# Will this change to a Trainium2 kernel pass its check?

The kernel runs 3 model parts in a row (pe, gru, lumina) on the 8 cores of one Trainium2 chip. It is written with Tile and Bass and kept as a source tree under src/, which a build step joins into one file. The check builds it, runs it in the instruction-level simulator with the race detector on, and compares the outputs with a reference. The source before the change passes.

## The change

~~~diff
--- a/src/pe/attention.py
+++ b/src/pe/attention.py
@@ -81,11 +81,11 @@
     v = nc.vector
     s.fm.wait(v, 5)
     s.fm.up(v.tensor_reduce(out=t["fm"][:, 5:6], in_=t["fm"][:, 0:5], axis=AX.X, op=ALU.min))
-    warm(nc, a, t, 5)
+    warm(nc, a, t, 7)
     s.fm.wait(nc.tensor, 6)
     s.ex.wait(nc.tensor, PER * len(BLOCKS))
     s.fl.up(nc.tensor.matmul(a.bank(0, 128, rows=slice(0, 1)), lhsT=t["fm"][:, 5:6], rhs=k.ident32[:, :], start=True, stop=True))
-    warm(nc, a, t, 4)
+    warm(nc, a, t, 6)
 def report(nc, a, t, s):
     v = nc.vector
     s.fl.wait(v, 1)
--- a/src/pe/back.py
+++ b/src/pe/back.py
@@ -42,7 +42,8 @@
         for own in "eg":
             ln_m.rstd(nc, t, k, s, own)
         s.pj.wait(nc.sync, 1)
-        tk["w_down"] = load.down(nc, t, ins, stream, 0) + tk["w_down"]
+        late = load.down(nc, t, ins, stream, 1)
+        tk["w_down"] = load.down(nc, t, ins, stream, 0) + late
         s.pj.wait(nc.sync, 3)
         tk |= l_load.projections(nc, t, ins, stream)
         close(nc, a, s, done, "dve act pe pool", [(s.mv, ["modv", 3])], most=s.h2)
--- a/src/pe/front.py
+++ b/src/pe/front.py
@@ -7,14 +7,14 @@
 def names(op, *numbers):
     return " ".join(f"{op}{n}" for n in numbers)
 LAST = attention.PER * len(attention.BLOCKS)
-PE = """H14 T0 H3 c0 c1 H3 T1 H3 c2 H3 T2 B K0 T3 Q0 c3 c4 c5 T4 x0 V0 T5 V1 T6 K1 T7 T8 y0 K2 T9 x1 k0 q0
+PE = """H14 T0 H4 c0 H3 T1 H3 c1 H2 T2 c2 B K0 T3 Q0 c3 T4 x0 V0 c4 T5 V1 c5 T6 K1 T7 T8 y0 K2 T9 x1 k0 q0
         x2 K3 V2a x3 V2b k1 k2 k3 s0 Q1a V3a s1 s2 w0 Q1b s3 w1 V3b y1 q1 s4 w2 V4 w3 s5 w4 s6 w5 Q2a s7 s8 w6 Q2b
         s9 w7 s10 w8 y2 s11 w9 s12 w10 q2 s13 w11
         """ + " ".join(f"s{n + 2} w{n}" for n in range(12, LAST - 2)) + f" w{LAST - 2} w{LAST - 1}"
-ACT = "T0 c0 c1 T1 c2 W T2 B K0 T3 Q0 c3 c4 c5 T4 V0 T5 V1 T6 K1 T7 T8 K2 T9 K3 V2 e0 e1 e2 Q1 e3 V3 e4 V4 e5 e6 e7 Q2 " + names("e", *range(8, LAST))
-DVE = """S0 G0 N0 S1 G1 S2 N1 G2 A W N2 S3 G3 S4 N3 G4 x0 S5 N4 G5 X0 S6 N5 G6 S7 N6 G7 S8 N7 G8 S9 N8 G9 y0 N9
-         x1 Y0 x2 X1 k0 x3 X2 q0 X3 Z0 k1 k2 k3 y1 q1 Y1 Z1 f0 d0 f1 y2 f2 Y2 Z2 q2 f3 d1 f4 f5 d2 f6 f7 d3 d4"""
-POOL = "R0 D0 D1 R1 D2 R2 D3 D4 R3 D5 R4 R5 R6 R7 R8 R9"
+ACT = "T0 c0 T1 c1 W T2 c2 B K0 T3 Q0 c3 T4 V0 c4 T5 V1 c5 T6 K1 T7 T8 K2 T9 K3 V2 e0 e1 e2 Q1 e3 V3 e4 V4 e5 e6 e7 Q2 " + names("e", *range(8, LAST))
+DVE = """S0 G0 N0 S1 G1 S2 N1 G2 A W N2 S3 G3 S4 N3 G4 S5 x0 N4 G5 S6 X0 N5 G6 S7 N6 G7 S8 N7 G8 S9 N8 G9 y0 x1 N9
+         Y0 x2 X1 k0 x3 X2 q0 X3 Z0 k1 k2 k3 y1 q1 Y1 Z1 f0 d0 f1 y2 f2 Y2 Z2 q2 f3 d1 f4 f5 d2 f6 f7 d3 d4"""
+POOL = "R0 D0 R1 D1 R2 D2 R3 D3 R4 D4 R5 D5 R6 R7 R8 R9"
 TURNS = Turns(pe=PE, act=ACT, dve=DVE)
 UNIT = {"K": 0, "Q": 1, "k": 0, "q": 1, "x": 0, "y": 1, "X": 0, "Y": 1}
 def section(tc, a, t, k, ins, stream):
@@ -104,17 +104,16 @@
         load.tables(nc, t, ins, stream, tk, nc.scalar, 1)
         tk.update(load.second(nc, t, s, ins, stream, tk))
         tk.update(l_load.modulation(nc, t, ins, stream))
-        tk.update(load.rows(nc, t, ins, stream))
         s.bz.up(nc.gpsimd.memset(t["bvrow"][:, :], 0.0))
         pool(POOL)
         pe(PE)
         act(ACT)
         dve(DVE)
         attention.report(nc, a, t, s)
-        s.vv.wait(nc.sync, 5)
-        s.ro.wait(nc.sync, 7)
+        s.pv.wait(nc.sync, 5)
+        s.pj.wait(nc.sync, 7)
         tk["w_mod"].append(l_load.w_mod(nc, t, ins, stream, 2))
-        tk["w_down"] = load.down(nc, t, ins, stream, 1)
+        tk.update(load.rows(nc, t, ins, stream))
         close(nc, a, s, done, "dve act pe pool", [(s.fg, ["flag", "send"])])
     return tk
 
--- a/src/pe/ln_m.py
+++ b/src/pe/ln_m.py
@@ -79,7 +79,9 @@
         for j in range(2, 4) if on_act else range(2):
             for f in range(2):
                 scale(nc, t, s, eng, 4 * f + j, t["h2T"][:, 4 * f + j, 96:160], a.bank_bf(3 - j // 2, 64, at=128 * (j % 2) + 64 * f))
-def prepare(nc, t, s):
+def prepare(nc, t, s, stream, tk):
+    for ticket in tk["bc"] + tk["bc_e"]:
+        stream.need(nc.vector, ticket)
     for own in "ge":
         s.bb.up(nc.vector.tensor_tensor(out=t["bb_" + own][:, :], in0=bc(t, own, "ls_m"), in1=bc(t, own, "b_down"), op=ALU.mult))
 def residual(nc, t, s):
--- a/src/pe/load.py
+++ b/src/pe/load.py
@@ -16,12 +16,13 @@
     k["gb"] = [stream.load(act, t["gb_a"][:, j, :], ins[name].rearrange("(p j) -> p j", j=8)) for j, name in enumerate(("pe_g_a", "pe_b_a"))]
     k["b"] = [stream.load(act, t["braw"][:, j, :], ins[name][:].partition_broadcast(1)) for j, name in enumerate(("pe_b_q", "pe_b_k", "pe_b_v"))]
     return k
-def own_rows(nc, t, ins, pid):
+def own_rows(nc, t, ins):
+    pid = nc.gpsimd.partition_id()
     g = ins["pe_x"][c.FIRST :, :].rearrange("(t s) d -> t s d", t=c.STEPS)
     for s in range(c.STEPS):
-        nc.sync.dma_start(out=t["xo_g"][16 * s : 16 * s + 16, :], in_=g[s, bass.ds(pid * 16, 16), :])
+        nc.gpsimd.dma_start(out=t["xo_g"][16 * s : 16 * s + 16, :], in_=g[s, bass.ds(pid * 16, 16), :])
     for n in range(2):
-        nc.sync.dma_start(out=t["xo_e"][64 * n : 64 * n + 64, :], in_=ins["pe_x"][bass.ds(pid * 64, 64), 512 * n : 512 * n + 512])
+        nc.gpsimd.dma_start(out=t["xo_e"][64 * n : 64 * n + 64, :], in_=ins["pe_x"][bass.ds(pid * 64, 64), 512 * n : 512 * n + 512])
 def tables(nc, t, ins, stream, tk, queue, j):
     tk["cs"] += rope.load(stream, queue, ins[("pe_cos", "pe_sin")[j]], t["csrow"], j, ((0, 4), (512, 4), (1024, 2)))
 def second(nc, t, s, ins, stream, tk):
--- a/src/pe/mlp_section.py
+++ b/src/pe/mlp_section.py
@@ -37,7 +37,7 @@
             mlp.gelu(nc, a, t, s, m)
         tables.duplicate(nc, t, s, stream, tk)
         s.gm.up(nc.vector.memset(t["gh0"][:, :], 0.0))
-        ln_m.prepare(nc, t, s)
+        ln_m.prepare(nc, t, s, stream, tk)
         ln_m.residual(nc, t, s)
         bound.squares(nc, t, s, stream, tk)
         tables.store(nc, a, t, s)
--- a/src/schedule.py
+++ b/src/schedule.py
@@ -33,16 +33,15 @@
     def before_mix():
         tk = front.section(tc, a, t, k, ins, stream)
         tc.no_sync_barrier()
-        pid = nc.sync.partition_id()
-        load.own_rows(nc, t, ins, pid)
+        load.own_rows(nc, t, ins)
         attention_true_max.again(tc, a, t, k)
-        return tk, pid
-    tk, pid = exchange.scatter(tc, [(t["recv"][:, :, :], t["send"][:, :, :])], body=before_mix)
+        return tk
+    tk = exchange.scatter(tc, [(t["recv"][:, :, :], t["send"][:, :, :])], body=before_mix)
     back.section(tc, a, t, k, ins, stream, tk)
     every = mod.gather(tc, t)
     mlp_section.section(tc, a, t, k, ins, stream, tk, every)
     tc.no_sync_barrier()
-    pid_act = nc.scalar.partition_id()
+    pid, pid_act = nc.sync.partition_id(), nc.scalar.partition_id()
     y0, y1 = pe_out.buffers(nc), gru_out.buffer(nc)
     to_first(tc, pe_out.sends_g(t, y0[0]), [y0[0][:, :]], "y0")
     tc.no_sync_barrier()
~~~

## Review

The diff rewrites the turn strings and the sync-queue waits in src/pe/front.py. This look follows from its hunk at line 7: what do the turn names c, x, X, S and T do, and to which engines do vv, ro, pv and pj belong?

~~~text
$ cat -n src/pe/front.py | sed -n '1,80p'
1	from src.common.sems import Sems, close
2	from src.common.turns import Turns, steps
3	from src.common.warm import warm
4	from src.lumina import load as l_load
5	from src.lumina import mod
6	from src.pe import attention, attention_true_max, ln_a, load, proj, qkv
7	def names(op, *numbers):
8	    return " ".join(f"{op}{n}" for n in numbers)
9	LAST = attention.PER * len(attention.BLOCKS)
10	PE = """H14 T0 H3 c0 c1 H3 T1 H3 c2 H3 T2 B K0 T3 Q0 c3 c4 c5 T4 x0 V0 T5 V1 T6 K1 T7 T8 y0 K2 T9 x1 k0 q0
11	        x2 K3 V2a x3 V2b k1 k2 k3 s0 Q1a V3a s1 s2 w0 Q1b s3 w1 V3b y1 q1 s4 w2 V4 w3 s5 w4 s6 w5 Q2a s7 s8 w6 Q2b
12	        s9 w7 s10 w8 y2 s11 w9 s12 w10 q2 s13 w11
13	        """ + " ".join(f"s{n + 2} w{n}" for n in range(12, LAST - 2)) + f" w{LAST - 2} w{LAST - 1}"
14	ACT = "T0 c0 c1 T1 c2 W T2 B K0 T3 Q0 c3 c4 c5 T4 V0 T5 V1 T6 K1 T7 T8 K2 T9 K3 V2 e0 e1 e2 Q1 e3 V3 e4 V4 e5 e6 e7 Q2 " + names("e", *range(8, LAST))
15	DVE = """S0 G0 N0 S1 G1 S2 N1 G2 A W N2 S3 G3 S4 N3 G4 x0 S5 N4 G5 X0 S6 N5 G6 S7 N6 G7 S8 N7 G8 S9 N8 G9 y0 N9
16	         x1 Y0 x2 X1 k0 x3 X2 q0 X3 Z0 k1 k2 k3 y1 q1 Y1 Z1 f0 d0 f1 y2 f2 Y2 Z2 q2 f3 d1 f4 f5 d2 f6 f7 d3 d4"""
17	POOL = "R0 D0 D1 R1 D2 R2 D3 D4 R3 D5 R4 R5 R6 R7 R8 R9"
18	TURNS = Turns(pe=PE, act=ACT, dve=DVE)
19	UNIT = {"K": 0, "Q": 1, "k": 0, "q": 1, "x": 0, "y": 1, "X": 0, "Y": 1}
20	def section(tc, a, t, k, ins, stream):
21	    nc, tk = tc.nc, {}
22	    s = Sems(tc, "pf", own="ws fg fin", pe="bm tr ct pj rt nr pv st2 po fl qt", act="be ht cs qb vv ex ln qs",
23	             dve="vec st ag hr t1 qc ro sq nk kb bd cl fm rc nd wo", pool="ve rs cd bz")
24	    def pe(order):
25	        for op, i, part in steps(order):
26	            m = 2 * i + UNIT.get(op, 0)
27	            if op == "M":
28	                mod.turn_cond(nc, a, t, k, s, stream, tk)
29	            elif op == "T":
30	                ln_a.transpose(nc, a, t, k, s, i)
31	            elif op == "B":
32	                ln_a.biases(nc, a, t, s, stream, tk)
33	            elif op == "H":
34	                warm(nc, a, t, i, 7)
35	            elif op in "xy":
36	                qkv.norms(nc, a, t, k, s, TURNS, m)
37	            elif op == "c":
38	                qkv.table_block(nc, a, t, k, s, i)
39	            elif op == "V":
40	                qkv.values(nc, a, t, s, i, part)
41	            elif op in "KQ":
42	                qkv.project(nc, a, t, s, TURNS, m, part)
43	            elif op in "sw":
44	                (attention.scores if op == "s" else attention.weigh)(nc, a, t, s, TURNS, i)
45	            else:
46	                qkv.rotate(nc, a, t, k, s, TURNS, m)
47	    def act(order):
48	        for op, i, _ in steps(order):
49	            if op == "W":
50	                ln_a.scale_weights(nc, t, s, stream, tk, nc.scalar, range(4))
51	            elif op == "T":
52	                ln_a.evacuate(nc, a, t, s, i)
53	            elif op == "B":
54	                ln_a.store_biases(nc, a, t, s)
55	            elif op == "c":
56	                qkv.store_block(nc, a, t, s, i)
57	            elif op == "V":
58	                qkv.store_values(nc, a, t, s, i)
59	            elif op == "e":
60	                attention.exponentials(nc, a, t, s, i)
61	            else:
62	                qkv.add_bias(nc, a, t, s, TURNS, 2 * i + UNIT[op])
63	    def dve(order):
64	        for op, i, _ in steps(order):
65	            m = 2 * i + UNIT.get(op, 0)
66	            if op == "S":
67	                ln_a.stats(nc, t, s, stream, tk, i)
68	            elif op == "G":
69	                ln_a.aggregate(nc, t, s, i)
70	            elif op == "N":
71	                ln_a.normalize(nc, t, s, i)
72	            elif op == "A":
73	                ln_a.gain(nc, t, s, stream, tk)
74	            elif op == "W":
75	                ln_a.scale_weights(nc, t, s, stream, tk, nc.vector, range(4, 8))
76	            elif op in "xy":
77	                qkv.square(nc, t, s, TURNS, m)
78	            elif op in "XY":
79	                qkv.maximum(nc, a, t, s, TURNS, m)
80	            elif op == "Z":
~~~

Lines 22 to 80 map the turns: c is qkv.table_block on PE and qkv.store_block on ACT, x is qkv.norms on PE and qkv.square on DVE, and vv belongs to ACT, ro to DVE, pv and pj to PE; their increments are not in these lines. Following the hunk at line 104 of the same file: what runs on sync and what is POOL's D?

~~~text
$ cat -n src/pe/front.py | sed -n '80,121p'
80	            elif op == "Z":
81	                qkv.bound(nc, t, s, TURNS, i)
82	            elif op == "d":
83	                attention.divide(nc, a, t, k, s, i)
84	            elif op == "f":
85	                proj.fold_scale(nc, t, s, stream, tk, i)
86	            else:
87	                qkv.combine(nc, a, t, s, TURNS, m)
88	    def pool(order):
89	        for op, i, _ in steps(order):
90	            if op == "R":
91	                ln_a.rstd(nc, t, k, s, i)
92	            else:
93	                qkv.duplicate(nc, t, s, stream, tk, i)
94	    done = {}
95	    a.used.clear()
96	    attention_true_max.expect_to_skip(tc)
97	    with tc.tile_critical(name="pe_front", done=done):
98	        tk.update(l_load.cond(nc, t, ins, stream))
99	        tk.update(load.first(nc, t, ins, stream))
100	        load.tables(nc, t, ins, stream, tk, nc.gpsimd, 0)
101	        pe("H6 M")
102	        mod.silu(nc, a, t, s)
103	        nc.scalar.preload_act_table_set("natural_log_exp_and_others")
104	        load.tables(nc, t, ins, stream, tk, nc.scalar, 1)
105	        tk.update(load.second(nc, t, s, ins, stream, tk))
106	        tk.update(l_load.modulation(nc, t, ins, stream))
107	        tk.update(load.rows(nc, t, ins, stream))
108	        s.bz.up(nc.gpsimd.memset(t["bvrow"][:, :], 0.0))
109	        pool(POOL)
110	        pe(PE)
111	        act(ACT)
112	        dve(DVE)
113	        attention.report(nc, a, t, s)
114	        s.vv.wait(nc.sync, 5)
115	        s.ro.wait(nc.sync, 7)
116	        tk["w_mod"].append(l_load.w_mod(nc, t, ins, stream, 2))
117	        tk["w_down"] = load.down(nc, t, ins, stream, 1)
118	        close(nc, a, s, done, "dve act pe pool", [(s.fg, ["flag", "send"])])
119	    return tk
~~~

Lines 107 to 117 show load.rows queued before the turns, and load.down 1 queued on sync behind vv 5 and ro 7; the change queues rows and w_mod 2 behind pv 5 and pj 7. POOL's D is qkv.duplicate, whose wait was not in those lines. Following the load.rows, load.down and own_rows names of the diff: which queue, tile and ticket does each use?

~~~text
$ cat -n src/pe/load.py | sed -n '1,62p'
1	from concourse import bass
2	from src.common import rope
3	from src.pe import config as c
4	VECS = (("pe_g_m", 0, 8), ("pe_b_m", 8, 8), ("pe_b_up", 16, 32))
5	BC = ("pe_ls_a", "pe_ls_m", "pe_b_down")
6	def first(nc, t, ins, stream):
7	    k = {"w": [], "cs": []}
8	    sp, act = nc.sync, nc.scalar
9	    x = ins["pe_x"].rearrange("(n p) d -> p n d", p=128)
10	    weights = {1: (1, "pe_w_k"), 2: (0, "pe_w_q"), 3: (2, "pe_w_v")}
11	    for i in range(c.TILES):
12	        k["x", i] = stream.load(sp, t["x"][:, i, :], x[:, i, :])
13	        if i in weights:
14	            m, name = weights[i]
15	            k["w"].append(stream.load(sp, t["wraw"][:, m, :, :], ins[name].rearrange("(p j) n -> p j n", j=8)))
16	    k["gb"] = [stream.load(act, t["gb_a"][:, j, :], ins[name].rearrange("(p j) -> p j", j=8)) for j, name in enumerate(("pe_g_a", "pe_b_a"))]
17	    k["b"] = [stream.load(act, t["braw"][:, j, :], ins[name][:].partition_broadcast(1)) for j, name in enumerate(("pe_b_q", "pe_b_k", "pe_b_v"))]
18	    return k
19	def own_rows(nc, t, ins, pid):
20	    g = ins["pe_x"][c.FIRST :, :].rearrange("(t s) d -> t s d", t=c.STEPS)
21	    for s in range(c.STEPS):
22	        nc.sync.dma_start(out=t["xo_g"][16 * s : 16 * s + 16, :], in_=g[s, bass.ds(pid * 16, 16), :])
23	    for n in range(2):
24	        nc.sync.dma_start(out=t["xo_e"][64 * n : 64 * n + 64, :], in_=ins["pe_x"][bass.ds(pid * 64, 64), 512 * n : 512 * n + 512])
25	def tables(nc, t, ins, stream, tk, queue, j):
26	    tk["cs"] += rope.load(stream, queue, ins[("pe_cos", "pe_sin")[j]], t["csrow"], j, ((0, 4), (512, 4), (1024, 2)))
27	def second(nc, t, s, ins, stream, tk):
28	    k = {}
29	    for ticket in tk["w"] + tk["cs"] + tk["gb"] + tk["b"]:
30	        stream.need(nc.sync, ticket)
31	    k["vec"] = [stream.load(nc.sync, t["vrow"][row : row + n, :], ins[name].rearrange("(c p) -> c p", p=128)) for name, row, n in VECS]
32	    k["ls_a"] = row(nc, t, ins, stream, 0)
33	    w_o, w_up = (ins[n].rearrange("(c p) n -> p c n", p=128) for n in ("pe_w_o", "pe_w_up"))
34	    k["w_o"] = [stream.load(nc.sync, t["w_o"][:, 4 * m : 4 * m + 4, :], w_o[:, 4 * m : 4 * m + 4, :]) for m in range(2)]
35	    for half in range(2):
36	        k["w_up", half] = [stream.load(nc.sync, t[f"w_up{half}"][:, 2 * m : 2 * m + 2, :], w_up[:, 2 * m : 2 * m + 2, 2048 * half : 2048 * half + 2048]) for m in range(4)]
37	    k["b_o"] = stream.load(nc.sync, t["b_o"][:, :], ins["pe_b_o"][:].partition_broadcast(1))
38	    s.hr.wait(nc.sync, c.TILES)
39	    return k
40	def row(nc, t, ins, stream, j):
41	    return stream.load(nc.sync, t["bc_g"][:, j, :], ins[BC[j]][:].partition_broadcast(128))
42	def rows(nc, t, ins, stream):
43	    k = {"bc": [row(nc, t, ins, stream, j) for j in (1, 2)], "bc_e": []}
44	    for n in range(2):
45	        for ticket in k["bc"]:
46	            stream.need(nc.sync, ticket)
47	        k["bc_e"].append(stream.load(nc.sync, t["bc_e"][64 * n : 64 * n + 64, :, :], t["bc_g"][64 * n : 64 * n + 64, 1:3, 512 * n : 512 * n + 512]))
48	    return k
49	def down(nc, t, ins, stream, part):
50	    w = ins["pe_w_down"].rearrange("(c p) n -> p c n", p=128)
51	    return [stream.load(nc.sync, t["w_down"][:, 4 * m : 4 * m + 4, :], w[:, 4 * m : 4 * m + 4, :]) for m in range(4 * part, 4 * part + 4)]
~~~

Lines 29 to 51 show rows loading bc_g on sync, then copying bc_g into bc_e after stream.need; own_rows writes xo_g and xo_e without a stream ticket. Hazards so far: late readers of bc_g and bc_e, late w_down, and shared memory of these tiles. Outside own_rows, lines 6 to 51 use stream: how do tickets and need work in src/common/stream.py?

~~~text
$ cat -n src/common/stream.py | sed -n '1,60p'
1	DEPTH = 12
2	class Stream:
3	    def __init__(self, tc):
4	        self.tc = tc
5	        self.rings = {}
6	        self.seen = {}
7	    def load(self, queue, out, in_):
8	        key = str(queue.engine)
9	        if key not in self.rings:
10	            self.rings[key] = [0, [self.tc.alloc_semaphore(f"load_{key.split('.')[-1]}_{i}") for i in range(DEPTH)]]
11	        ring = self.rings[key]
12	        turn, sem = ring[0] // DEPTH, ring[1][ring[0] % DEPTH]
13	        if turn:
14	            queue.wait_ge(sem, 16 * turn)
15	        queue.dma_start(out=out, in_=in_).then_inc(sem, 16)
16	        ring[0] += 1
17	        return sem, 16 * (turn + 1)
18	    def need(self, engine, ticket):
19	        sem, value = ticket
20	        key = (str(engine.engine), sem.num)
21	        if value > self.seen.get(key, 0):
22	            engine.wait_ge(sem, value)
23	            self.seen[key] = value
~~~

Lines 7 to 23 show a per-queue ring of DEPTH 12 whose reused semaphore first awaits its older load on the same queue, and need, which skips a value already awaited. Following the names moved by the diff: which lines read bc_g, bc_e, xo_g, xo_e, bb_ and w_down, and where are those tiles placed?

~~~text
$ grep -rnE 'bc_[ge]|"bc|bc\(t|"bc_|xo_|"bb_|\.bb\.|w_down|own_rows|"w_mod"|partition_id|\.fm\.|\.pj\.|\.pv\.|[^a-z]pid' src
src/main.py:6:    return cols | vecs | {"gru_h0": (MESH, None), "lumina_w_down": (MESH, None)}
src/pe/proj.py:5:def bc(t, own, name):
src/pe/proj.py:7:    return t["bc_" + own][0 : OWN[own], i + 1 if own == "g" else i, :]
src/pe/proj.py:13:    s.wo.up(nc.vector.tensor_tensor(out=t["w_o"][:, ch, :], in0=t["w_o"][:, ch, :], in1=t["bc_g"][:, 0, :], op=ALU.mult))
src/pe/proj.py:17:    s.pp.up(nc.vector.tensor_tensor(out=t["lb_o"][:, :], in0=t["bc_g"][0:1, 0, :], in1=t["b_o"][:, :], op=ALU.mult))
src/pe/proj.py:23:        pe.matmul(place(a, own, n), lhsT=k.ident[0:m, 0:m], rhs=t["xo_" + own][:, cols], start=True, stop=False, skip_group_check=True)
src/pe/proj.py:36:    s.pj.up(last)
src/pe/mlp.py:27:        stream.need(nc.tensor, tk["w_down"][m // 4])
src/pe/mlp.py:28:        last = nc.tensor.matmul(a.bank(2 + n, rows=slice(0, 96)), lhsT=t["hid"][:, m, 0:96], rhs=t["w_down"][:, m, 512 * n : 512 * n + 512], start=i == 0, stop=i == M - 1)
src/pe/mlp.py:32:        last = nc.tensor.matmul(a.bank(6, rows=slice(64 * n, 64 * n + 64)), lhsT=t["hid"][:, i, 96:160], rhs=t["w_down"][:, i, 512 * n : 512 * n + 512], start=i == 0, stop=i == M - 1)
src/pe/mlp.py:39:    tmp = t["bb_" + own][:, cols]
src/pe/mlp.py:40:    s.fy.up(nc.vector.tensor_tensor(out=tmp, in0=a.bank(2 + n if own == "g" else 6, rows=rows), in1=bc(t, own, "ls_m")[:, cols], op=ALU.mult))
src/pe/front.py:116:        tk["w_mod"].append(l_load.w_mod(nc, t, ins, stream, 2))
src/pe/front.py:117:        tk["w_down"] = load.down(nc, t, ins, stream, 1)
src/pe/plan.py:12:    "w_down": ("A", 0, (128, 32, 1024), BF),
src/pe/plan.py:45:    "xo_g": ("D", 39936, (96, 1024), BF),
src/pe/plan.py:46:    "xo_e": ("D", 41984, (128, 512), BF),
src/pe/plan.py:47:    "bc_g": ("D", 43008, (128, 3, 1024), BF),
src/pe/plan.py:49:    "bc_e": ("D", 53248, (128, 2, 512), BF),
src/pe/plan.py:57:    "bb_g": ("D", 19456, (96, 1024), F32),
src/pe/plan.py:58:    "bb_e": ("D", 23552, (128, 512), F32),
src/pe/ln_m.py:21:    s.pj.wait(nc.vector, READY[own, n])
src/pe/ln_m.py:34:    s.fm.up(norm.fold_mix(nc, a.bank(3, 2), k.mix2, mv(t, "e")))
src/pe/ln_m.py:36:    s.fm.wait(nc.vector, 1)
src/pe/ln_m.py:84:        s.bb.up(nc.vector.tensor_tensor(out=t["bb_" + own][:, :], in0=bc(t, own, "ls_m"), in1=bc(t, own, "b_down"), op=ALU.mult))
src/pe/ln_m.py:86:    s.bb.wait(nc.vector, 2)
src/pe/ln_m.py:88:        s.xm.up(nc.vector.tensor_tensor(out=t["xb_" + own][:, :], in0=t["xb_" + own][:, :], in1=t["bb_" + own][:, :], op=ALU.add))
src/pe/attention.py:65:    s.fm.up(v.tensor_reduce(out=t["fm"][:, b : b + 1], in_=cl, axis=AX.X, op=ALU.min))
src/pe/attention.py:82:    s.fm.wait(v, 5)
src/pe/attention.py:83:    s.fm.up(v.tensor_reduce(out=t["fm"][:, 5:6], in_=t["fm"][:, 0:5], axis=AX.X, op=ALU.min))
src/pe/attention.py:85:    s.fm.wait(nc.tensor, 6)
src/pe/attention.py:92:    s.fm.up(v.tensor_reduce(out=t["fm"][0:1, 6:7], in_=a.bank(0, 128, rows=slice(0, 1)), axis=AX.X, op=ALU.min))
src/pe/attention.py:93:    s.fm.wait(v, 7)
src/pe/mlp_section.py:14:        s.bb.wait(nc.sync, 2)
src/pe/back.py:44:        s.pj.wait(nc.sync, 1)
src/pe/back.py:45:        tk["w_down"] = load.down(nc, t, ins, stream, 0) + tk["w_down"]
src/pe/back.py:46:        s.pj.wait(nc.sync, 3)
src/pe/load.py:19:def own_rows(nc, t, ins, pid):
src/pe/load.py:22:        nc.sync.dma_start(out=t["xo_g"][16 * s : 16 * s + 16, :], in_=g[s, bass.ds(pid * 16, 16), :])
src/pe/load.py:24:        nc.sync.dma_start(out=t["xo_e"][64 * n : 64 * n + 64, :], in_=ins["pe_x"][bass.ds(pid * 64, 64), 512 * n : 512 * n + 512])
(75 lines in all)
~~~

The grep lists plan.py lines 12 to 58 as placements, with xo_g and xo_e next to bc_g and bc_e in region D and w_down in A, and readers in proj.py, mlp.py and ln_m.py. Overlap of bytes decides several hazards. This look follows that list: which tiles of src/pe/plan.py share the bytes of bc_g, bc_e, xo_g, xo_e and w_down?

~~~text
$ cat -n src/pe/plan.py | sed -n '1,78p'
1	from src.common.arena import BF, F32, I32
2	PLAN = {
3	    "x": ("A", 0, (128, 10, 1024), BF),
4	    "hT": ("A", 20480, (128, 8, 1280), BF),
5	    "wraw": ("A", 40960, (128, 3, 8, 128), BF),
6	    "wqkv": ("A", 47104, (128, 3, 8, 128), BF),
7	    "hrow0": ("A", 53248, (128, 1024), BF),
8	    "hrow1": ("A", 55296, (128, 1024), BF),
9	    "hrow2": ("D", 30720, (128, 1024), BF),
10	    "qk0": ("A", 57344, (128, 2, 1280), BF),
11	    "csrow": ("A", 62464, (128, 2, 10, 32), BF),
12	    "w_down": ("A", 0, (128, 32, 1024), BF),
13	    "w_up0": ("B", 0, (128, 8, 2048), BF),
14	    "w_up1": ("B", 32768, (128, 8, 2048), BF),
15	    "w_o": ("C", 0, (128, 8, 1024), BF),
16	    "vec": ("D", 3136, (128, 48), F32),
17	    "gain": ("D", 3328, (128, 8), F32),
18	    "gb_a": ("D", 3424, (128, 2, 8), BF),
19	    "mv": ("D", 3456, (128, 16, 2), F32),
20	    "rs": ("D", 3584, (128, 16), F32),
21	    "beff": ("D", 3648, (128, 4), F32),
22	    "raw": ("D", 3680, (128, 2, 12), F32),
23	    "ksm": ("D", 3360, (128, 16), F32),
24	    "fm": ("D", 3808, (128, 8), F32),
25	    "flag": ("D", 3840, (1, 1), I32),
26	    "fmx": ("D", 2912, (128, 2, 3), F32),
27	    "cosT": ("D", 4096, (128, 1280), BF),
28	    "sinT": ("D", 6656, (128, 1280), BF),
29	    "Q": ("D", 9216, (128, 1280), BF),
30	    "K": ("D", 11776, (128, 1280), BF),
31	    "csdup": ("D", 19456, (128, 2, 10, 128), BF),
32	    "V": ("D", 14336, (128, 10, 192), BF),
33	    "bvrow": ("D", 18176, (128, 128), BF),
34	    "braw": ("D", 28672, (1, 3, 128), BF),
35	    "sq0": ("D", 25600, (128, 512), BF),
36	    "sq1": ("D", 26624, (128, 512), BF),
37	    "rope_tmp": ("D", 32768, (128, 2, 512), BF),
38	    "PT": ("D", 19456, (128, 3, 1024), BF),
39	    "nmx": ("D", 27648, (128, 10, 2), BF),
40	    "nmT": ("D", 28160, (128, 256), BF),
41	    "rc": ("D", 30720, (128, 2, 256), F32),
42	    "cl": ("D", 61440, (128, 2, 256), F32),
43	    "send": ("D", 34816, (128, 8, 160), BF),
44	    "recv": ("D", 37376, (128, 8, 160), BF),
45	    "xo_g": ("D", 39936, (96, 1024), BF),
46	    "xo_e": ("D", 41984, (128, 512), BF),
47	    "bc_g": ("D", 43008, (128, 3, 1024), BF),
48	    "b_o": ("D", 49152, (1, 1024), BF),
49	    "bc_e": ("D", 53248, (128, 2, 512), BF),
50	    "xb_g": ("D", 55296, (96, 1024), F32),
51	    "xb_e": ("D", 59392, (128, 512), F32),
52	    "h2T": ("D", 61440, (128, 8, 160), BF),
53	    "ones": ("D", 64000, (128, 128), BF),
54	    "vrow": ("D", 64256, (48, 128), BF),
55	    "hid": ("D", 4096, (128, 32, 160), BF),
56	    "lb_o": ("D", 19456, (1, 1024), BF),
57	    "bb_g": ("D", 19456, (96, 1024), F32),
58	    "bb_e": ("D", 23552, (128, 512), F32),
59	    "h2_g": ("D", 25600, (96, 1024), BF),
60	    "h2_e": ("D", 27648, (128, 512), BF),
61	    "y_g": ("D", 28672, (96, 1024), BF),
62	    "y_e": ("D", 30720, (128, 512), BF),
63	}
~~~

The plan puts bc_g, bc_e, xo_g and xo_e in D from 39936 up, sharing no bytes with another PE tile, and w_down's upper half over the end of hT, wraw, wqkv, hrow0, hrow1, qk0 and csrow. The open turn hazards include c4 and c5 after V0 and V1, and D later on POOL. Following table_block, store_block, duplicate and the pj count: which banks and waits do they use in src/pe/qkv.py?

~~~text
$ cat -n src/pe/qkv.py | sed -n '1,80p'
1	from concourse import mybir
2	from src.common import rope
3	from src.pe import config as c
4	AF = mybir.ActivationFunctionType
5	ALU = mybir.AluOpType
6	AX = mybir.AxisListType
7	OPS = ("KQ", "kq", "xy", "XY")
8	BANK = (2, 3, 2, 3, 7, 6, 2)
9	TURN_BANK = (4, 5, 4, 7, 5, 6, 7)
10	BEFORE = {2: ("XY", 0), 3: ("XY", 1), 6: ("XY", 2)}
11	TURN_BEFORE = {2: ("kq", 0), 4: ("kq", 1), 6: ("XY", 4), 3: ("kq", 6), 5: ("XY", 5)}
12	V_BANK = 6
13	def unit(m):
14	    name = "Q" if m % 2 else "K"
15	    return (0 if m % 2 else 1), *c.GROUPS[name][m // 2], name
16	def group(name, row):
17	    return 2 * max(g for g, (at, _) in enumerate(c.GROUPS[name]) if at <= row) + (name == "Q")
18	def count(turns, engine, ops, m):
19	    return turns(engine, ops, ops[m % 2], m // 2)
20	def duplicate(nc, t, s, stream, tk, x):
21	    stream.need(nc.gpsimd, tk["cs"][x])
22	    j, _, w, tile = block(x)
23	    for h in range(2):
24	        last = rope.duplicate(nc, t["csrow"], t["csdup"], slice(tile, tile + w), j, h)
25	    s.cd.up(last)
26	def block(x):
27	    return x // 3, *((0, 4, 0), (512, 4, 4), (1024, 2, 8))[x % 3]
28	def table_block(nc, a, t, k, s, x):
29	    j, at, w, tile = block(x)
30	    s.cd.wait(nc.tensor, x + 1)
31	    s.cs.wait(nc.tensor, x - 1)
32	    for n in range(w):
33	        last = nc.tensor.transpose(a.bank_bf(4 + x % 2, 128, at=128 * n), t["csdup"][:, j, tile + n, :], k.ident)
34	    s.ct.up(last)
35	def store_block(nc, a, t, s, x):
36	    j, at, w, _ = block(x)
37	    s.ct.wait(nc.scalar, x + 1)
38	    out = t[("cosT", "sinT")[j]][:, at : at + 128 * w].rearrange("q (p n) -> q p n", n=w)
39	    s.cs.up(nc.scalar.copy(out, a.bank_bf(4 + x % 2, 128 * w).rearrange("q (n p) -> q p n", n=w)))
40	def freed(nc, s, turns, by):
41	    if by:
42	        ops, m = by
43	        (s.nk if ops == "XY" else s.t1).wait(nc.tensor, count(turns, "dve", ops, m))
44	def project(nc, a, t, s, turns, m, part=""):
45	    col, at, n, _ = unit(m)
46	    s.ws.wait(nc.tensor, 8)
47	    s.ht.wait(nc.tensor, (at + n) // 128)
48	    freed(nc, s, turns, BEFORE.get(m))
49	    s.vv.wait(nc.tensor, 5 if m == 5 else 0)
50	    for ch in range(4 if part == "b" else 0, 4 if part == "a" else c.K):
51	        last = nc.tensor.matmul(a.bank(BANK[m], n), lhsT=t["wqkv"][:, col, ch, :], rhs=t["hT"][:, ch, at : at + n], start=ch == 0, stop=ch == c.K - 1, skip_group_check=True)
52	    if part != "a":
53	        s.pj.up(last)
54	def add_bias(nc, a, t, s, turns, m):
55	    col, at, n, _ = unit(m)
56	    s.be.wait(nc.scalar, 1)
57	    s.pj.wait(nc.scalar, count(turns, "pe", "KQ", m))
58	    s.qb.up(nc.scalar.activation(t["qk0"][:, col, at : at + n], a.bank(BANK[m], n), AF.Identity, bias=t["beff"][:, col : col + 1]))
59	def rotate(nc, a, t, k, s, turns, m):
60	    col, at, n, _ = unit(m)
61	    s.qb.wait(nc.tensor, count(turns, "act", "KQ", m))
62	    s.cs.wait(nc.tensor, 6)
63	    freed(nc, s, turns, TURN_BEFORE.get(m))
64	    s.rt.up(nc.tensor.matmul(a.bank(TURN_BANK[m], n), lhsT=k.rot, rhs=t["qk0"][:, col, at : at + n], start=True, stop=True, skip_group_check=True))
65	def combine(nc, a, t, s, turns, m):
66	    col, at, n, name = unit(m)
67	    cols, turn = slice(at, at + n), count(turns, "dve", "kq", m)
68	    q, tmp = t["qk0"][:, col, cols], t["rope_tmp"][:, turn % 2, 0:n]
69	    s.cs.wait(nc.vector, 6)
70	    s.ro.wait(nc.vector, turn - 2)
71	    s.rt.wait(nc.vector, count(turns, "pe", "kq", m))
72	    s.t1.up(nc.vector.tensor_tensor(out=tmp, in0=a.bank(TURN_BANK[m], n), in1=t["sinT"][:, cols], op=ALU.mult))
73	    s.qc.up(nc.vector.tensor_tensor(out=q, in0=q, in1=t["cosT"][:, cols], op=ALU.mult))
74	    s.qc.wait(nc.vector, turn)
75	    s.ro.up(nc.vector.tensor_tensor(out=t[name][:, cols], in0=q, in1=tmp, op=ALU.add))
76	MARGIN = 1 + 1 / 64
77	K_ALL, Q_UNITS, OTHER, BIAS, LARGER = 4, 5, 8, 11, 14
78	def square(nc, t, s, turns, m):
79	    col, at, n, _ = unit(m)
80	    q = t["qk0"][:, col, at : at + n]
~~~

Lines 30 to 33 show table_block in bank 4 + x % 2, guarded by cs x - 1 and cd x + 1; lines 8 to 12 place projections in banks 2, 3, 7, 6 and rotations from bank 4 on. The change puts c4 behind x0 and V0 and c5 behind V1, so this look continues in the same file: which banks do norms and values write, and does either meet bank 4 of c4?

~~~text
$ cat -n src/pe/qkv.py | sed -n '80,140p'
80	    q = t["qk0"][:, col, at : at + n]
81	    s.qb.wait(nc.vector, count(turns, "act", "KQ", m))
82	    if m > 1:
83	        s.nr.wait(nc.vector, count(turns, "pe", "xy", m - 2))
84	    s.sq.up(nc.vector.tensor_tensor(out=t[f"sq{m % 2}"][:, 0:n], in0=q, in1=q, op=ALU.mult))
85	def norms(nc, a, t, k, s, turns, m):
86	    n = unit(m)[2]
87	    s.sq.wait(nc.tensor, count(turns, "dve", "xy", m))
88	    s.nr.up(nc.tensor.matmul(a.bank(BANK[m], n), lhsT=k.head_mean, rhs=t[f"sq{m % 2}"][:, 0:n], start=True, stop=True, skip_group_check=True))
89	def maximum(nc, a, t, s, turns, m):
90	    n, at = unit(m)[2], (Q_UNITS if m % 2 else 0) + m // 2
91	    s.nr.wait(nc.vector, count(turns, "pe", "xy", m))
92	    s.nk.up(nc.vector.tensor_reduce(out=t["ksm"][:, at : at + 1], in_=a.bank(BANK[m], n), axis=AX.X, op=ALU.max))
93	def bound(nc, t, s, turns, u):
94	    v, x = nc.vector, t["ksm"]
95	    s.nk.wait(v, count(turns, "dve", "XY", 2 * u + 1))
96	    step = lambda inst: s.kb.wait(v, s.kb.up(inst))
97	    first = K_ALL if u == 0 else Q_UNITS + u
98	    n = Q_UNITS + u + 1 - first
99	    if u == 0:
100	        s.nk.wait(v, max(count(turns, "dve", "XY", m) for m in (0, 2, 4, 6)))
101	        step(v.tensor_reduce(out=x[:, K_ALL : K_ALL + 1], in_=x[:, 0:K_ALL], axis=AX.X, op=ALU.max))
102	    for h in range(2):
103	        last = v.tensor_copy(x[64 * h : 64 * h + 64, OTHER : OTHER + n], x[64 - 64 * h : 128 - 64 * h, first : first + n])
104	    step(last)
105	    step(v.tensor_tensor(out=x[:, LARGER + 2 - n : LARGER + 2], in0=x[:, first : first + n], in1=x[:, OTHER : OTHER + n], op=ALU.max))
106	    s.bd.up(v.tensor_scalar(x[:, BIAS + u : BIAS + u + 1], x[:, LARGER + 1 : LARGER + 2], x[:, LARGER : LARGER + 1], -c.SCALE * c.HEAD / 2 * MARGIN, ALU.add, ALU.mult))
107	def values(nc, a, t, s, v, part=""):
108	    s.ws.wait(nc.tensor, 8)
109	    s.ht.wait(nc.tensor, 2 * v + 2)
110	    s.be.wait(nc.tensor, 1)
111	    s.vv.wait(nc.tensor, v)
112	    for i in {"": (0, 1), "a": (0,), "b": (1,)}[part]:
113	        ps = a.bank(V_BANK, 128, at=128 * i)
114	        for ch in range(c.K):
115	            nc.tensor.matmul(ps, lhsT=t["hT"][:, ch, 128 * (2 * v + i) : 128 * (2 * v + i) + 128], rhs=t["wqkv"][:, 2, ch, :], start=ch == 0, stop=False)
116	        last = nc.tensor.matmul(ps, lhsT=t["ones"][:, :], rhs=t["bvrow"][:, :], start=False, stop=True)
117	    if part != "a":
118	        s.pv.up(last)
119	def store_values(nc, a, t, s, v):
120	    s.pv.wait(nc.scalar, v + 1)
121	    out = t["V"][:, 2 * v : 2 * v + 2, :].rearrange("p n (x d) -> p n x d", x=3)[:, :, 0::2, :]
122	    s.vv.up(nc.scalar.copy(out, a.bank(V_BANK, 256).rearrange("p (n x d) -> p n x d", n=2, x=2)))
~~~

Norms use banks 2, 3, 6 and 7 (BANK, line 8) and values bank 6, so neither meets bank 4 of c4; the banks of T and B are still open. Line 118 raises pv after the hT matmuls of its own values block, while ro 7 followed qk0. Following the w_mod 2 line of the diff: where does w_mod lie, and who needs its ticket?

~~~text
$ grep -rnE 'w_mod|tk\["bc|def (scatter|again|warm|gather)|import bc|prepare\(|gpsimd\.(dma|partition|coll|wait|iota|load)|\("A", (2|3|4|5|6)[0-9]{4}' src
src/main.py:4:    cols = {n: (None, MESH) for n in ("pe_w_q", "pe_w_k", "pe_w_v", "lumina_w_mod", "lumina_w_q", "lumina_w_k", "lumina_w_v", "lumina_w_gate", "lumina_w_up")}
src/pe/proj.py:14:def prepare(nc, t, s, stream, tk):
src/pe/front.py:116:        tk["w_mod"].append(l_load.w_mod(nc, t, ins, stream, 2))
src/pe/attention_true_max.py:10:def again(tc, a, t, k):
src/pe/plan.py:4:    "hT": ("A", 20480, (128, 8, 1280), BF),
src/pe/plan.py:5:    "wraw": ("A", 40960, (128, 3, 8, 128), BF),
src/pe/plan.py:6:    "wqkv": ("A", 47104, (128, 3, 8, 128), BF),
src/pe/plan.py:7:    "hrow0": ("A", 53248, (128, 1024), BF),
src/pe/plan.py:8:    "hrow1": ("A", 55296, (128, 1024), BF),
src/pe/plan.py:10:    "qk0": ("A", 57344, (128, 2, 1280), BF),
src/pe/plan.py:11:    "csrow": ("A", 62464, (128, 2, 10, 32), BF),
src/pe/ln_m.py:82:def prepare(nc, t, s):
src/pe/mlp_section.py:40:        ln_m.prepare(nc, t, s)
src/pe/back.py:31:        proj.prepare(nc, t, s, stream, tk)
src/common/warm.py:1:def warm(nc, a, t, n, bank=7, times=4):
src/common/exchange.py:4:def scatter(tc, pairs, pattern="R p S f -> S p R f", body=nothing):
src/common/exchange.py:11:def gather(tc, recv, send, pattern="R p f -> S p R f", hold=False, body=nothing):
src/lumina/attention_true_max.py:8:def again(tc, a, t, k, flag):
src/lumina/plan.py:3:    "w_mod": ("A", 0, (128, 12, 1152), BF),
src/lumina/plan.py:31:    "lw_ob": ("A", 24576, (128, 4, 1536), BF),
src/lumina/plan.py:32:    "lw_gate": ("A", 36864, (128, 12, 512), BF),
src/lumina/plan.py:33:    "lw_up": ("A", 49152, (128, 12, 512), BF),
src/lumina/mod.py:15:        stream.need(nc.tensor, tk["w_mod"][ch // 4])
src/lumina/mod.py:17:            last = nc.tensor.matmul(a.bank(7, c.W, rows=slice(32 * n, 32 * n + 1)), lhsT=t["condb"][:, ch : ch + 1], rhs=t["w_mod"][:, ch, c.W * n : c.W * n + c.W], start=ch == 0, stop=False)
src/lumina/mod.py:29:def gather(tc, t):
src/lumina/load.py:8:    k["w_mod"] = [w_mod(nc, t, ins, stream, m) for m in range(2)]
src/lumina/load.py:10:def w_mod(nc, t, ins, stream, m):
src/lumina/load.py:11:    w = ins["lumina_w_mod"].rearrange("(c p) n -> p c n", p=128)
src/lumina/load.py:12:    return stream.load(nc.sync, t["w_mod"][:, 4 * m : 4 * m + 4, :], w[:, 4 * m : 4 * m + 4, :])
~~~

Lumina plan line 3 gives w_mod A 0 with 2304 bytes per row, so part 2 is 8 x 2304 = 18432 to 12 x 2304 = 27648, inside x and hT, not qk0; pv 5 and pj 7 follow the hT reads. The change moves c2 behind T2 and nearer B; following ln_a.transpose and ln_a.biases: which banks and waits do they use?

~~~text
$ cat -n src/pe/ln_a.py | sed -n '8,87p'
8	    s.vec.up(nc.vector.tensor_copy(t["gain"][:, :], t["gb_a"][:, 0, :]))
9	def biases(nc, a, t, s, stream, tk):
10	    pe = nc.tensor
11	    for ticket in [tk["gb"][1]] + tk["w"] + tk["b"]:
12	        stream.need(pe, ticket)
13	    b_a, one = t["gb_a"][:, 1, :], t["ones"][0:1, 0:1]
14	    for m in range(2):
15	        for ch in range(c.K):
16	            pe.matmul(a.bank(6, 1, at=m), lhsT=t["wraw"][:, m, ch, :], rhs=b_a[:, ch : ch + 1], start=ch == 0, stop=False)
17	        pe.matmul(a.bank(6, 1, at=m), lhsT=t["braw"][:, m, :], rhs=one, start=False, stop=True)
18	    row = a.bank(6, 128, rows=slice(0, 1), at=64)
19	    for ch in range(c.K):
20	        pe.matmul(row, lhsT=b_a[:, ch : ch + 1], rhs=t["wraw"][:, 2, ch, :], start=ch == 0, stop=False)
21	    s.bm.up(pe.matmul(row, lhsT=one, rhs=t["braw"][:, 2, :], start=False, stop=True))
22	def store_biases(nc, a, t, s):
23	    s.bm.wait(nc.scalar, 1)
24	    s.bz.wait(nc.scalar, 1)
25	    nc.scalar.copy(t["beff"][:, 0:2], a.bank(6, 2))
26	    s.be.up(nc.scalar.copy(t["bvrow"][0:1, :], a.bank(6, 128, rows=slice(0, 1), at=64)))
27	def scale_weights(nc, t, s, stream, tk, eng, chunks):
28	    s.vec.wait(eng, 1)
29	    for ticket in tk["w"]:
30	        stream.need(eng, ticket)
31	    for ch in chunks:
32	        out, w, g = t["wqkv"][:, :, ch, :], t["wraw"][:, :, ch, :], t["gain"][:, ch : ch + 1]
33	        if eng is nc.scalar:
34	            s.ws.up(eng.activation(out, w, AF.Copy, scale=g))
35	        else:
36	            s.ws.up(eng.tensor_scalar(out, w, g, None, ALU.mult))
37	def stats(nc, t, s, stream, tk, i):
38	    stream.need(nc.vector, tk["x", i])
39	    raw = t["raw"][:, i % 2, :]
40	    for j in range(2):
41	        s.st.up(nc.vector.bn_stats(out=raw[:, 6 * j : 6 * j + 6], in_=t["x"][:, i, 512 * j : 512 * j + 512]))
42	def aggregate(nc, t, s, i):
43	    s.st.wait(nc.vector, 2 * i + 2)
44	    s.ag.up(nc.vector.bn_aggr(out=t["mv"][:, i, :], in_=t["raw"][:, i % 2, :]))
45	def rstd(nc, t, k, s, i):
46	    s.ag.wait(nc.gpsimd, i + 1)
47	    s.rs.up(norm.rstd(nc, t["mv"][:, i, 1:2], t["rs"][:, i : i + 1], k.mhalf[:, 0:1], c.EPS, s.ve))
48	def normalize(nc, t, s, i):
49	    s.rs.wait(nc.vector, i + 1)
50	    s.tr.wait(nc.vector, i - 2)
51	    s.hr.up(norm.normalize(nc, t[f"hrow{i % 3}"][:, :], t["x"][:, i, :], t["mv"][:, i, 0:1], t["rs"][:, i : i + 1]))
52	def transpose(nc, a, t, k, s, i):
53	    s.hr.wait(nc.tensor, i + 1)
54	    s.ht.wait(nc.tensor, i - 1)
55	    ps, h = a.bank_bf(i % 2), t[f"hrow{i % 3}"]
56	    for ch in range(c.K):
57	        last = nc.tensor.transpose(ps[:, 128 * ch : 128 * ch + 128], h[:, ch :: c.K], k.ident)
58	    s.tr.up(last)
59	def evacuate(nc, a, t, s, i):
60	    s.tr.wait(nc.scalar, i + 1)
61	    ps = a.bank_bf(i % 2).rearrange("p (c r) -> p c r", c=c.K)
62	    s.ht.up(nc.scalar.copy(t["hT"][:, :, 128 * i : 128 * i + 128], ps))
~~~

ln_a transposes use banks 0 and 1 and the biases bank 6, so c2, c4 and c5 share no bank with T, B, V or x there. Open are, among others, the bc_g and bc_e readers and own_rows on gpsimd. The diff calls ln_m.prepare from mlp_section.section: which DVE instructions stand before it, who else waits on bb, and what does sync do?

~~~text
$ cat -n src/pe/mlp_section.py | sed -n '1,62p'
1	from src.common.sems import Sems, close
2	from src.gru import drive
3	from src.gru import load as gru_load
4	from src.lumina import bound, fold, mod, tables
5	from src.lumina import load as l_load
6	from src.pe import ln_m, mlp
7	def section(tc, a, t, k, ins, stream, tk, every):
8	    nc = tc.nc
9	    s = Sems(tc, "pm", own="ge y fin", pe="mt gt bt lt lp up dn", pool="ld", dve="mc bs lf lw lc fy se gm bb xm lq ls lb lf2")
10	    done = {}
11	    a.used.clear()
12	    with tc.tile_critical(name="pe_mlp", done=done):
13	        s.gm.wait(nc.sync, 1)
14	        s.bb.wait(nc.sync, 2)
15	        tk |= gru_load.small(nc, t, ins, stream)
16	        row = stream.load(nc.sync, t["modrow"][:, :], every.rearrange("r o (c p) -> (r o c) p", p=128))
17	        s.up.wait(nc.sync, mlp.M // 2)
18	        tk |= gru_load.w_in(nc, t, ins, stream)
19	        s.up.wait(nc.sync, mlp.M)
20	        tk |= gru_load.weights(nc, t, ins, stream)
21	        s.lw.wait(nc.sync, 1)
22	        s.bt.wait(nc.sync, 1)
23	        tk |= l_load.mlp_down(nc, t, ins, stream)
24	        for m in range(mlp.M):
25	            mlp.up(nc, a, t, s, stream, tk, m)
26	            if m == 24:
27	                tables.transpose(nc, a, t, k, s)
28	        s.ge.wait(nc.tensor, mlp.M - 3)
29	        fold.head_vectors(nc, a, t, k, s, stream, tk)
30	        bound.spread(nc, a, t, s)
31	        mod.columns(nc, a, t, k, s, stream, row)
32	        s.lc.wait(nc.tensor, 1)
33	        mlp.down_g(nc, a, t, s, stream, tk, 0)
34	        fold.biases(nc, a, t, s, stream, tk)
35	        mlp.down_g(nc, a, t, s, stream, tk, 1)
36	        for m in range(mlp.M):
37	            mlp.gelu(nc, a, t, s, m)
38	        tables.duplicate(nc, t, s, stream, tk)
39	        s.gm.up(nc.vector.memset(t["gh0"][:, :], 0.0))
40	        ln_m.prepare(nc, t, s)
41	        ln_m.residual(nc, t, s)
42	        bound.squares(nc, t, s, stream, tk)
43	        tables.store(nc, a, t, s)
44	        mod.store_columns(nc, a, t, s)
45	        fold.projections(nc, t, s, stream, tk)
46	        drive.selectors(nc, t, k, s)
47	        mlp.finish(nc, a, t, s, "g", 0)
48	        fold.store(nc, a, t, s)
49	        bound.store(nc, a, t, s)
50	        mlp.finish(nc, a, t, s, "g", 1)
51	        close(nc, a, s, done, "dve act pe pool", [(s.ge, ["hid", 2]), (s.y, ["y_g"])], [every])
~~~

Lines 36 to 45 put prepare on DVE behind the gh0 memset, while sync waits for bb 2 only at line 14, after its earlier queue, so the new ticket waits form no cycle there. Following own_rows's move to nc.gpsimd and the bc tickets: where does gpsimd appear, and which lines of src/ name bc?

~~~text
$ grep -rnE 'gpsimd\.|nc\.gpsimd[,)]|"bc|bc\(t,|bc_[eg]"|partition_id|xo_|body|collective' src
src/pe/proj.py:5:def bc(t, own, name):
src/pe/proj.py:7:    return t["bc_" + own][0 : OWN[own], i + 1 if own == "g" else i, :]
src/pe/proj.py:13:    s.wo.up(nc.vector.tensor_tensor(out=t["w_o"][:, ch, :], in0=t["w_o"][:, ch, :], in1=t["bc_g"][:, 0, :], op=ALU.mult))
src/pe/proj.py:17:    s.pp.up(nc.vector.tensor_tensor(out=t["lb_o"][:, :], in0=t["bc_g"][0:1, 0, :], in1=t["b_o"][:, :], op=ALU.mult))
src/pe/proj.py:23:        pe.matmul(place(a, own, n), lhsT=k.ident[0:m, 0:m], rhs=t["xo_" + own][:, cols], start=True, stop=False, skip_group_check=True)
src/pe/mlp.py:40:    s.fy.up(nc.vector.tensor_tensor(out=tmp, in0=a.bank(2 + n if own == "g" else 6, rows=rows), in1=bc(t, own, "ls_m")[:, cols], op=ALU.mult))
src/pe/front.py:100:        load.tables(nc, t, ins, stream, tk, nc.gpsimd, 0)
src/pe/front.py:108:        s.bz.up(nc.gpsimd.memset(t["bvrow"][:, :], 0.0))
src/pe/plan.py:45:    "xo_g": ("D", 39936, (96, 1024), BF),
src/pe/plan.py:46:    "xo_e": ("D", 41984, (128, 512), BF),
src/pe/plan.py:47:    "bc_g": ("D", 43008, (128, 3, 1024), BF),
src/pe/plan.py:49:    "bc_e": ("D", 53248, (128, 2, 512), BF),
src/pe/ln_m.py:42:        s.ag.wait(nc.gpsimd, 2)
src/pe/ln_m.py:44:        s.fo.wait(nc.gpsimd, 2)
src/pe/ln_m.py:84:        s.bb.up(nc.vector.tensor_tensor(out=t["bb_" + own][:, :], in0=bc(t, own, "ls_m"), in1=bc(t, own, "b_down"), op=ALU.mult))
src/pe/ln_a.py:46:    s.ag.wait(nc.gpsimd, i + 1)
src/pe/load.py:22:        nc.sync.dma_start(out=t["xo_g"][16 * s : 16 * s + 16, :], in_=g[s, bass.ds(pid * 16, 16), :])
src/pe/load.py:24:        nc.sync.dma_start(out=t["xo_e"][64 * n : 64 * n + 64, :], in_=ins["pe_x"][bass.ds(pid * 64, 64), 512 * n : 512 * n + 512])
src/pe/load.py:41:    return stream.load(nc.sync, t["bc_g"][:, j, :], ins[BC[j]][:].partition_broadcast(128))
src/pe/load.py:43:    k = {"bc": [row(nc, t, ins, stream, j) for j in (1, 2)], "bc_e": []}
src/pe/load.py:45:        for ticket in k["bc"]:
src/pe/load.py:47:        k["bc_e"].append(stream.load(nc.sync, t["bc_e"][64 * n : 64 * n + 64, :, :], t["bc_g"][64 * n : 64 * n + 64, 1:3, 512 * n : 512 * n + 512]))
src/pe/qkv.py:21:    stream.need(nc.gpsimd, tk["cs"][x])
src/gru/recur.py:75:    s.hm.wait(nc.gpsimd, n + 1)
src/gru/recur.py:76:    s.hl.wait(nc.gpsimd, 2 * n + 2)
src/gru/recur.py:79:    s.kp.up(nc.gpsimd.tensor_copy(out, src))
src/schedule.py:36:        pid = nc.sync.partition_id()
src/schedule.py:40:    tk, pid = exchange.scatter(tc, [(t["recv"][:, :, :], t["send"][:, :, :])], body=before_mix)
src/schedule.py:45:    pid_act = nc.scalar.partition_id()
src/schedule.py:50:                    body=lambda: gru_section.section(tc, a, t, k, ins, stream, tk, every))
src/common/first.py:12:    with tc.collective(replica_groups=ALL, shared_outs=wholes, sems=1, stream=stream) as cc:
src/common/norm.py:11:        first = nc.gpsimd.tensor_scalar(out, var, eps, None, ALU.add)
src/common/norm.py:13:        first = nc.gpsimd.tensor_scalar(out, var, sign, eps, ALU.mult, ALU.add)
src/common/norm.py:14:    sem.wait(nc.gpsimd, sem.up(first))
src/common/norm.py:15:    return nc.gpsimd.tensor_tensor(out=out, in0=out, in1=mhalf, op=ALU.pow)
src/common/consts.py:20:        nc.gpsimd.memset(i32[:, :], 0.0)
src/common/consts.py:21:        nc.gpsimd.affine_select(out=i32[:, :], in_=i32[:, :], compare_op=ALU.not_equal, fill=1.0, base=0, pattern=[[-1, 128]], channel_multiplier=1)
src/common/rope.py:11:    return nc.gpsimd.tensor_copy(dst, csrow[:, j, tiles, :].unsqueeze(3).broadcast_to([128, n, 32, 2]))
src/common/exchange.py:4:def scatter(tc, pairs, pattern="R p S f -> S p R f", body=nothing):
src/common/exchange.py:5:    with tc.collective(replica_groups=ALL, shared_outs=[r for r, _ in pairs], sems=len(pairs)) as cc:
(60 lines in all)
~~~

The grep shows own_rows writing xo_g and xo_e and the printed bc readers on DVE (proj.py 13 and 17, mlp.py 40, ln_m.py 84); 20 of 60 lines stayed unprinted and gpsimd's part in the exchange was not shown. The question now is whether the check agrees that own_rows on the gpsimd queue is harmless.

## Verdict

1. The change delays rows and w_down's upper half, gates w_mod 2 by pv 5 and pj 7, moves own_rows to gpsimd and reorders turns. 2. w_mod 2 covers A 8 x 2304 = 18432 to 12 x 2304 = 27648 (lumina/plan.py 3), within x and hT. load.py 38 awaits hr; qkv.py 53 and 118 raise pj and pv after the hT reads. qk0 at 57344 is untouched, so vv and ro are not needed. 3. w_down's upper half overlays qk0 and csrow, but now waits in back for pj 1, behind attention; back's own lines were not read in full. The list keeps part 0 before part 1 for mlp.py 27. 4. bc_g and bc_e arrive later; prepare now needs each bc ticket on DVE before ln_m.py 84, and mlp.py 40 reads ls_m on DVE behind it. stream.py 21 skips a wait only for a value no higher than one the same engine already awaited on that semaphore. Sync waits for bb at mlp_section.py 14 after issuing rows, so no cycle appears. 5. c uses banks 4 and 5, T 0 and 1, B and V 6, x 2 or 7; PE and ACT keep one order for c. POOL D5 follows R5, which needs G5, while PE c5 follows V1. S5 follows G3. x1 needs K1, ahead of T9, so N9 may follow. 6. Open: Tile's ordering of own_rows on gpsimd around the exchange, likely tracked as on sync. It weighs most and likely comes out clean.

Forecast: passes.

## The check

~~~text
tile_stack_pe_gru_lumina.py: 50 modules, 2194 lines
Relative error of output 0 in the simulator: 3.136e-03
Relative error of output 1 in the simulator: 4.563e-03
Relative error of output 2 in the simulator: 5.006e-03
1 passed
~~~

## What the pass rests on

The check passed, which settles the open own_rows question for this run but not the reason for safety. The new gate before w_mod 2 protects bytes of A read as hT by Q2a after V4 in the PE order. This patch asks whether pj 7 alone keeps that DMA off those reads once pv 5 has been met.

The wait for pj 7 on sync in src/pe/front.py holds the DMA of w_mod part 2, A bytes 18432 to 27648, until Q2b has raised pj. The tile hT begins at A 20480, so its chunks 0 and 1 and most of chunk 2 lie under that DMA. V4 raises pv 5, but Q2a reads hT chunks 0 to 3 later on PE, behind w5. Without the wait nothing seen in the lines read orders the DMA write with Q2a, so the race detector should name w_mod against hT, or the read check should find foreign bytes first.

~~~diff
--- a/src/pe/front.py
+++ b/src/pe/front.py
@@ -111,7 +111,6 @@
         dve(DVE)
         attention.report(nc, a, t, s)
         s.pv.wait(nc.sync, 5)
-        s.pj.wait(nc.sync, 7)
         tk["w_mod"].append(l_load.w_mod(nc, t, ins, stream, 2))
         tk.update(load.rows(nc, t, ins, stream))
         close(nc, a, s, done, "dve act pe pool", [(s.fg, ["flag", "send"])])
~~~

The check likely fails with a data race in the simulator: the w_mod part 2 DMA on sync against the PE matmul of Q2a reading hT. A conflicting-read message on the same bytes is likely the alternative.

~~~text
tile_stack_pe_gru_lumina.py: 50 modules, 2193 lines
E   concourse.bass_interp.WorkerRaceCondition: Worker process crashed during simulation: 1 (exit code 1), 2 (exit code 1), 3 (exit code 1), 4 (exit code 1), 5 (exit code 1), 6 (exit code 1), 7 (exit code 1), 8 (exit code 1)
E   Worker 1 raised bass_rust.RaceCondition: Single-core race (core 0)
E   WRITE(timed_kernel/w_mod_166) without proper synchronization with prior op READ(timed_kernel/hT_107) which is PE instruction #363, but this WRITE is only synchronized with PE instructions through #342. The current op is SDMA packets on HWDGE queue of SP (qSPDynamicHW) engines 0,1,2,3,4,5,6,7,8,9,10,11,12,13,14,15 (#33 on engine 0).
E   Prior Instruction I-866 :  PE Matmult out=[dt.float32@banks67_set:[[1024, 128], [1, 512]]] in=[dt.bfloat16@timed_kernel/hT_107_set+768:[[10240, 128], [1, 512]], dt.bfloat16@timed_kernel/wqkv_109_set:[[3072, 128], [1, 128]]] start_tensor_calc=True stop_tensor_calc=False tile_size=(128, 128) tile_position=(0, 0)  layer=timed_kernel
E   Current Instruction I-1458 :  SP DMACopy wait:S[load_SP_9]>=32 out=[dt.bfloat16@timed_kernel/w_mod_166_set+9216:[[13824, 128], [1152, 4], [1, 1152]]] in=[dt.bfloat16@lumina_w_mod_set+1179648:[[1152, 128], [147456, 4], [1, 1152]]] queue=qSPDynamicHW mode=Copy oob_is_err=True cce_op=AluOpType.bypass single_packet=False ant_dge_precooked=True  update:S[load_SP_9]+=16 layer=timed_kernel
E   Prior READ AP: PhysicalAccessPattern(ap=[[10240, 128], [1, 512]], offset=768, dtype=dt.bfloat16, dynamic_ap_info=None, memref='timed_kernel/hT_107', memsetref='timed_kernel/hT_107_set', shape_register=None, bass_ap=None)
E   Current WRITE AP: PhysicalAccessPattern(ap=[[13824, 128], [1152, 4], [1, 1152]], offset=9216, dtype=dt.bfloat16, dynamic_ap_info=None, memref='timed_kernel/w_mod_166', memsetref='timed_kernel/w_mod_166_set', shape_register=None, bass_ap=None)
E   Shadow view of prior READ:611
E   Shadow view of current WRITE:652
E   Prior Instruction Traceback:
E     File "test_sim_stack_pe_gru_lumina.py", line 1161, in test_tile_stack_pe_gru_lumina
E       _rtest()
E     File "test_sim_stack_pe_gru_lumina.py", line 867, in test_tile_stack_pe_gru_lumina
E       _ret = tile_stack_pe_gru_lumina_kernel(tc, ins, outs)
E     File "src/main.py:8, in tile_stack_pe_gru_lumina_kernel
E       schedule__run(tc, ins, outs)
E     File "src/schedule.py:39, in schedule__run
E       tk = common_exchange__scatter(tc, [(t["recv"][:, :, :], t["send"][:, :, :])], body=before_mix)
E     File "src/common/exchange.py:6, in common_exchange__scatter
E       made = body()
E     File "src/schedule.py:34, in before_mix
E       tk = pe_front__section(tc, a, t, k, ins, stream)
E     File "src/pe/front.py:109, in pe_front__section
E       pe(pe_front__PE)
E     File "src/pe/front.py:42, in pe
E       pe_qkv__project(nc, a, t, s, pe_front__TURNS, m, part)
E     File "src/pe/qkv.py:51, in pe_qkv__project
E       last = nc.tensor.matmul(a.bank(pe_qkv__BANK[m], n), lhsT=t["wqkv"][:, col, ch, :], rhs=t["hT"][:, ch, at : at + n], start=ch == 0, stop=ch == pe_config__K - 1, skip_group_check=True)
E   Current Instruction Traceback:
E     File "test_sim_stack_pe_gru_lumina.py", line 1161, in test_tile_stack_pe_gru_lumina
E       _rtest()
E     File "test_sim_stack_pe_gru_lumina.py", line 867, in test_tile_stack_pe_gru_lumina
E       _ret = tile_stack_pe_gru_lumina_kernel(tc, ins, outs)
E     File "src/main.py:8, in tile_stack_pe_gru_lumina_kernel
E       schedule__run(tc, ins, outs)
E     File "src/schedule.py:39, in schedule__run
E       tk = common_exchange__scatter(tc, [(t["recv"][:, :, :], t["send"][:, :, :])], body=before_mix)
E     File "src/common/exchange.py:6, in common_exchange__scatter
E       made = body()
E     File "src/schedule.py:34, in before_mix
...
E     File "src/common/stream.py:15, in load
E       queue.dma_start(out=out, in_=in_).then_inc(sem, 16)
E   caused by RuntimeError: in instruction I-1458: OpDebugInfo(OpDebugInfoData { op_name: None, tensorizer_id: None, filename: Some("tile_stack_pe_gru_lumina.py"), lineno: Some(209), bass_funcname: Some("common_stream__Stream.load"), kernel_name: Some("test_tile_stack_pe_gru_lumina:timed_kernel"), 
E   (The other workers' errors are in this exception's `raised`, and on stderr.)
1 failed
~~~

## Why

In src/pe/front.py the changed kernel queues the DMA of w_mod part 2 on sync behind pv 5 and pj 7. In region A that part overlays the first chunks of hT, which Q2a reads after V4 has raised pv 5; pj 7 comes with Q2b. The changed kernel passed; with only the pj wait removed, the run ended in RaceCondition: the w_mod write against PE instruction #363, a read of hT in project, while synchronized only through #342. The runs do not isolate the later rows, the later w_down half, the turn orders or own_rows on gpsimd. Carry away: the w_mod part 2 load over hT held when sync waited for counts that follow the last hT reads (vv 5 with ro 7 before, pv 5 with pj 7 after), and failed with pv 5 but without pj 7.

Read before the verdict: src/pe/front.py:1-80, src/pe/front.py:80-121, src/pe/load.py:1-62, src/common/stream.py:1-60, src/pe/plan.py:1-78, src/pe/qkv.py:1-80, src/pe/qkv.py:80-140, src/pe/ln_a.py:8-87, src/pe/mlp_section.py:1-62.
